# Will this change to a Trainium2 kernel pass its check?

The kernel runs 3 model parts in a row (glmedge, zamba, falcon3) on the 8 cores of one Trainium2 chip. It is written with Tile and Bass and kept as a source tree under src/, which a build step joins into one file. The check builds it, runs it in the instruction-level simulator with the race detector on, and compares the outputs with a reference. The source before the change passes.

## The change

~~~diff
--- a/src/common/stream.py
+++ b/src/common/stream.py
@@ -2,7 +2,7 @@
 from concourse import mybir
 from src.common.arena import Place
 from src.common.types import BF16, P
-DEPTH, RUN = 16, 2048
+DEPTH, RUN = 16, 512
 RATE = 220.0
 BEHIND = mybir.DependencyInfo(mybir.DependencyClass.Sync, mybir.DependencyReason.DATA)
 class Stream:
--- a/src/glmedge/plan.py
+++ b/src/glmedge/plan.py
@@ -12,7 +12,7 @@
 V, K_T, Q_T = Place("temp_b", 3840, 256, TILES), Place("temp_b", 4608), Place("temp_b", 5376, 512, 2)
 PROBS, PROBS_T, MIXED = Place("temp_b", 6400, 1536, 2), Place("temp_b", 9472, 1536, 2), Place("temp_b", 12544, 512, TILES)
 SILU, HID, HID_T = Place("temp_a", 0, 768, 2), Place("temp_a", 1536, 768, 2), Place("temp_a", 3072, 1536, 2)
-AT_ONCE = 12
+AT_ONCE = 16
 class Glmedge:
     def __init__(self, k):
         self.k, self.w = k, k.of(NAME)
@@ -57,8 +57,8 @@
             k.stream.load(tile, piece)
         for n, (tile, piece) in enumerate(in_turn(self.gate.loads(w["w_gate"]), self.up.loads(w["w_up"]))):
             if n < AT_ONCE:
-                k.stream.load(tile, piece, run=2 * HIDDEN)
+                k.stream.load(tile, piece)
             else:
-                k.stream.add("gate and up", tile, piece, run=2 * HIDDEN)
+                k.stream.add("gate and up", tile, piece)
         self.down.add("down", w["w_down"])
 
~~~

## Review

Nothing has been printed yet beyond the change, which lowers RUN in src/common/stream.py and raises AT_ONCE in src/glmedge/plan.py. What do DEPTH and RUN govern in the stream, and which waits does a load receive there?

~~~text
$ cat -n src/common/stream.py | sed -n '1,80p'
1	from collections import deque
2	from concourse import mybir
3	from src.common.arena import Place
4	from src.common.types import BF16, P
5	DEPTH, RUN = 16, 2048
6	RATE = 220.0
7	BEHIND = mybir.DependencyInfo(mybir.DependencyClass.Sync, mybir.DependencyReason.DATA)
8	class Stream:
9	    def __init__(self, k):
10	        self.k, self.turn, self.queue = k, 0, deque()
11	        self.ring = [k.tc.alloc_semaphore(f"stream_{n}") for n in range(DEPTH)]
12	        self.mark = None
13	    def load(self, tile, *pieces, run=RUN):
14	        sem = self.ring[self.turn % DEPTH]
15	        self.turn += 1
16	        with self.k.tc.tile_critical(name=f"load_{self.turn}", done={(sem, 16 * len(pieces)): [tile]}) as section:
17	            for dst, src in pieces:
18	                self.k.nc.sync.dma_start(dst, src, max_dma_last_dim=run).then_inc(sem, 16)
19	        return section
20	    def add(self, label, tile, *pieces, run=RUN):
21	        self.queue.append((label, tile, pieces, run))
22	    def _next(self):
23	        _, tile, pieces, run = self.queue.popleft()
24	        section = self.load(tile, *pieces, run=run)
25	        if self.mark:
26	            self.k.tc.add_manual_dep(section, self.mark.ins.name, BEHIND, reason="the stream follows PE")
27	        return sum(dst.nbytes() for dst, _ in pieces)
28	    def flow(self):
29	        while True:
30	            yield self._next() / RATE if self.queue else 500
31	    def need(self, label):
32	        while any(one[0] == label for one in self.queue):
33	            self._next()
34	class Weight:
35	    VIEWS = {"tile": "(n p) c -> p n c", "run": "(p n) c -> p n c", "pair": "(r p j) c -> p r j c"}
36	    def __init__(self, k, place, name, rows, columns, each, order="tile"):
37	        self.k, self.each, self.order, self.tiles = k, each, order, []
38	        for first in range(0, rows // P, each):
39	            at = Place(place.region, place.offset + first * columns * 2)
40	            self.tiles.append(k.arena.tile(at, [P, each, columns], BF16, f"{name}_{first}"))
41	    def loads(self, source):
42	        pairs = self.order == "pair"
43	        view = source.rearrange(self.VIEWS[self.order], p=P, **({"j": 2} if pairs else {}))
44	        step = self.each // 2 if pairs else self.each
45	        for i, tile in enumerate(self.tiles):
46	            to = tile[:].rearrange("p (r j) c -> p r j c", j=2) if pairs else tile[:]
47	            yield tile, (to, view[:, i * step : i * step + step])
48	    def add(self, label, source):
49	        for tile, piece in self.loads(source):
50	            self.k.stream.add(label, tile, piece)
51	    def __getitem__(self, at):
52	        n, columns = at if isinstance(at, tuple) else (at, slice(None))
53	        return self.tiles[n // self.each][:, n % self.each, columns]
54	def in_turn(*each):
55	    for loads in zip(*each):
56	        yield from loads
~~~

Nothing has been printed yet of src/glmedge/plan.py beyond the change, which drops run=2 * HIDDEN at two places there. Which tiles are loaded there, and at which places in memory?

~~~text
$ cat -n src/glmedge/plan.py | sed -n '1,70p'
1	from concourse import bass
2	from src.common.arena import Place
3	from src.common.stream import Weight, in_turn
4	from src.common.types import BF16, F32, KT, OWN, P, TILES, WIDTH
5	from src.glmedge.config import HIDDEN, NAME
6	WQ, WK, WV = Place("qkv", 0), Place("qkv", 8192), Place("qkv", 12288)
7	WO, GATE, UP, DOWN = Place("wo", 0), Place("gate_up", 0), Place("gate_up", 24576), Place("down", 0)
8	X, X_OWN = Place("down", 0, 4096, TILES), Place("zin", 32768)
9	COS, SIN, GAIN, GAIN_RAW = (Place("const", at) for at in (3456, 3648, 3840, 3904))
10	STATS, FACTORS = Place("temp_b", 14080, 32, 16), Place("const", 4064, 32, TILES)
11	QK, TURNED_QK, BY_COS, BY_SIN = (Place("temp_b", at) for at in (0, 1536, 2304, 3072))
12	V, K_T, Q_T = Place("temp_b", 3840, 256, TILES), Place("temp_b", 4608), Place("temp_b", 5376, 512, 2)
13	PROBS, PROBS_T, MIXED = Place("temp_b", 6400, 1536, 2), Place("temp_b", 9472, 1536, 2), Place("temp_b", 12544, 512, TILES)
14	SILU, HID, HID_T = Place("temp_a", 0, 768, 2), Place("temp_a", 1536, 768, 2), Place("temp_a", 3072, 1536, 2)
15	AT_ONCE = 12
16	class Glmedge:
17	    def __init__(self, k):
18	        self.k, self.w = k, k.of(NAME)
19	        tile = k.arena.tile
20	        self.x = [tile(X, [P, WIDTH], BF16, "x", i) for i in range(TILES)]
21	        self.x_own = tile(X_OWN, [P, TILES, OWN], BF16, "x_own")
22	        self.wq, self.wk, self.wv = (Weight(k, at, name, WIDTH, n, 8, "run") for at, name, n in ((WQ, "wq", 256), (WK, "wk", P), (WV, "wv", P)))
23	        self.wo = Weight(k, WO, "wo", WIDTH, OWN, 8)
24	        self.gate, self.up = (Weight(k, at, name, WIDTH, HIDDEN, 2, "pair") for at, name in ((GATE, "gate"), (UP, "up")))
25	        self.down = Weight(k, DOWN, "down", HIDDEN, WIDTH, 1)
26	        self.cos, self.sin = tile(COS, [P, TILES, 32], BF16, "cos"), tile(SIN, [P, TILES, 32], BF16, "sin")
27	        self.k_t = tile(K_T, [P, TILES * P], BF16, "k_t")
28	        self.v, self.x1, self.factor, self.qk, self.hid, self.hid_t = {}, {}, {}, {}, {}, {}
29	        self.rounded, self.x2, self.turned = {}, {}, []
30	    def stat(self, n, width=1, place=STATS):
31	        return self.k.arena.tile(place, [P, width], F32, "stat", n)
32	    def load_first(self):
33	        k, w = self.k, self.w
34	        load = lambda *args: k.stream.load(*args, run=4096)
35	        load(self.x[0], (self.x[0][:], w["x"][:P, :]))
36	        raw = k.arena.tile(GAIN_RAW, [P, KT], BF16, "gain_raw")
37	        self.gain = k.arena.tile(GAIN, [P, KT], F32, "gain")
38	        load(raw, (raw[:], w["g_a"].rearrange("(p n) -> p n", p=P)))
39	        k.nc.vector.tensor_copy(self.gain[:], raw[:])
40	        first, second = zip(*(tuple(weight.loads(w[name])) for weight, name in ((self.wq, "w_q"), (self.wk, "w_k"), (self.wv, "w_v"))))
41	        for tile, piece in first:
42	            load(tile, piece)
43	        load(self.x[1], (self.x[1][:], w["x"][P : 2 * P, :]))
44	        for tile, piece in second:
45	            load(tile, piece)
46	        for tile, name in ((self.cos, "cos"), (self.sin, "sin")):
47	            load(tile, (tile[:], w[name].rearrange("(i p) c -> p i c", p=P)))
48	        load(self.x[2], (self.x[2][:], w["x"][2 * P :, :]))
49	    def load_vectors(self):
50	        self.k.vectors.pair("g_m", self.w["g_m"])
51	    def load_own(self):
52	        own = self.w["x"][:, bass.ds(self.k.early_rank * OWN, OWN)].rearrange("(i p) c -> p i c", p=P)
53	        self.k.nc.gpsimd.dma_start(self.x_own[:], own)
54	    def load_rest(self):
55	        k, w = self.k, self.w
56	        for tile, piece in self.wo.loads(w["w_o"]):
57	            k.stream.load(tile, piece)
58	        for n, (tile, piece) in enumerate(in_turn(self.gate.loads(w["w_gate"]), self.up.loads(w["w_up"]))):
59	            if n < AT_ONCE:
60	                k.stream.load(tile, piece, run=2 * HIDDEN)
61	            else:
62	                k.stream.add("gate and up", tile, piece, run=2 * HIDDEN)
63	        self.down.add("down", w["w_down"])
~~~

Lines 20-33 of src/common/stream.py show a queue drained by flow and need. Which files of src/ call the stream's load, add, flow, need and mark, or name RUN, AT_ONCE, DEPTH and max_dma_last_dim?

~~~text
$ grep -rnE 'stream|RUN\b|AT_ONCE|DEPTH|max_dma_last_dim|load_rest|load_first' src
src/schedule.py:11:    g.load_first()
src/schedule.py:12:    g.load_rest()
src/schedule.py:47:    k.stream.need("gate and up")
src/schedule.py:58:        k.stream.need("down")
src/schedule.py:99:        k.stream.need("states")
src/schedule.py:102:        k.stream.need("values")
src/schedule.py:106:            k.stream.need("out")
src/schedule.py:112:        k.stream.need("gate")
src/common/stream.py:5:DEPTH, RUN = 16, 2048
src/common/stream.py:11:        self.ring = [k.tc.alloc_semaphore(f"stream_{n}") for n in range(DEPTH)]
src/common/stream.py:13:    def load(self, tile, *pieces, run=RUN):
src/common/stream.py:14:        sem = self.ring[self.turn % DEPTH]
src/common/stream.py:18:                self.k.nc.sync.dma_start(dst, src, max_dma_last_dim=run).then_inc(sem, 16)
src/common/stream.py:20:    def add(self, label, tile, *pieces, run=RUN):
src/common/stream.py:26:            self.k.tc.add_manual_dep(section, self.mark.ins.name, BEHIND, reason="the stream follows PE")
src/common/stream.py:50:            self.k.stream.add(label, tile, piece)
src/common/weave.py:19:        self.clock, self.stream = 0, None
src/common/weave.py:28:            self.stream.pass_time(ns)
src/common/kernel.py:5:from src.common.stream import Stream
src/common/kernel.py:18:        self.stream = Stream(self)
src/common/kernel.py:19:        self.loom.stream = Side(self.stream.flow(), 26000)
src/zamba/inproj.py:30:        k.stream.mark = nc.tensor.matmul(z.steps[i], k.exchange.operand(i, n), z.wdt[:, n, :], start=n == 0, stop=n == KT - 1)
src/zamba/inproj.py:33:        k.stream.mark = nc.tensor.matmul(bank[:, :P], z.wbc[:, n, :], k.exchange.operand(i, n), start=n == 0, stop=n == KT - 1)
src/zamba/inproj.py:42:            k.stream.mark = k.nc.tensor.matmul(to, w, k.exchange.operand(i, n), start=n == 0, stop=n == KT - 1)
src/zamba/inproj.py:50:        k.stream.mark = k.nc.tensor.matmul(to, k.exchange.operand(i, n), z.wz[n], start=n == 0, stop=n == KT - 1)
src/zamba/plan.py:3:from src.common.stream import Weight
src/zamba/plan.py:64:        k, w, add = self.k, self.w, self.k.stream.add
src/zamba/out.py:23:            k.stream.mark = nc.tensor.matmul(bank[:], mix_t[:, m, :], w, start=m == 0, stop=m == 3)
src/glmedge/mlp.py:21:                k.stream.mark = nc.tensor.matmul(to[:, :HALF], x, w[n, at], start=n == 0, stop=n == KT - 1)
src/glmedge/mlp.py:44:                k.stream.mark = nc.tensor.matmul(bank[:], g.hid_t[i][:, m, :], w, start=m == 0, stop=m == BLOCKS - 1)
src/glmedge/plan.py:3:from src.common.stream import Weight, in_turn
src/glmedge/plan.py:15:AT_ONCE = 12
src/glmedge/plan.py:32:    def load_first(self):
src/glmedge/plan.py:34:        load = lambda *args: k.stream.load(*args, run=4096)
src/glmedge/plan.py:54:    def load_rest(self):
src/glmedge/plan.py:57:            k.stream.load(tile, piece)
src/glmedge/plan.py:59:            if n < AT_ONCE:
src/glmedge/plan.py:60:                k.stream.load(tile, piece, run=2 * HIDDEN)
src/glmedge/plan.py:62:                k.stream.add("gate and up", tile, piece, run=2 * HIDDEN)
src/glmedge/wo.py:8:        k.stream.mark = nc.tensor.matmul(bank[:, :OWN], mixed, g.wo[n], start=n == 0, stop=n == KT - 1)
(47 lines in all)
~~~

Lines 5-14 of src/glmedge/plan.py place GATE and UP in the region gate_up and wo in the region wo. Which lines in src/ set those regions, and which other tiles lie in them?

~~~text
$ grep -rnE 'gate_up|"wo"|"down"|"qkv"|HIDDEN|WIDTH =|WIDTH,.*=' src
src/schedule.py:48:    loom.weave(mlp.gate_up(k, g, 0, (0, 1)), second, last)
src/schedule.py:57:            loom.weave(mlp.gate_up(k, g, i + 1, (0,)), keys_0, *sides)
src/schedule.py:58:        k.stream.need("down")
src/schedule.py:64:            loom.weave(mlp.gate_up(k, g, i + 1, (1,)), keys_0, *sides)
src/common/arena.py:5:    "gate_up": 49152,
src/common/arena.py:6:    "down": 24576,
src/common/arena.py:7:    "qkv": 16384,
src/common/arena.py:8:    "wo": 8192,
src/common/types.py:9:WIDTH = 2048
src/zamba/plan.py:6:WZ, WVAL, WBC, WDT, WO = Place("zin", 0), Place("zin", 16384), Place("zin", 32768), Place("zin", 36864), Place("qkv", 0)
src/glmedge/config.py:5:HIDDEN = 768
src/glmedge/mlp.py:6:from src.glmedge.config import EPS, HIDDEN
src/glmedge/mlp.py:8:HALF, BLOCKS = HIDDEN // 2, HIDDEN // P
src/glmedge/mlp.py:13:def gate_up(k, g, i, halves):
src/glmedge/mlp.py:15:    banks = [k.arena.pair("gate_up") for _ in halves]
src/glmedge/mlp.py:40:        for c, (bank, copy) in enumerate(zip(k.arena.pair("down"), (nc.scalar.copy, nc.vector.tensor_copy))):
src/glmedge/plan.py:5:from src.glmedge.config import HIDDEN, NAME
src/glmedge/plan.py:6:WQ, WK, WV = Place("qkv", 0), Place("qkv", 8192), Place("qkv", 12288)
src/glmedge/plan.py:7:WO, GATE, UP, DOWN = Place("wo", 0), Place("gate_up", 0), Place("gate_up", 24576), Place("down", 0)
src/glmedge/plan.py:8:X, X_OWN = Place("down", 0, 4096, TILES), Place("zin", 32768)
src/glmedge/plan.py:23:        self.wo = Weight(k, WO, "wo", WIDTH, OWN, 8)
src/glmedge/plan.py:24:        self.gate, self.up = (Weight(k, at, name, WIDTH, HIDDEN, 2, "pair") for at, name in ((GATE, "gate"), (UP, "up")))
src/glmedge/plan.py:25:        self.down = Weight(k, DOWN, "down", HIDDEN, WIDTH, 1)
src/glmedge/plan.py:60:                k.stream.load(tile, piece, run=2 * HIDDEN)
src/glmedge/plan.py:62:                k.stream.add("gate and up", tile, piece, run=2 * HIDDEN)
src/glmedge/plan.py:63:        self.down.add("down", w["w_down"])
src/glmedge/wo.py:5:    bank = k.arena.wide("wo") if side else k.arena.pair("wo")[0]
src/glmedge/qkv.py:5:    bank, _ = k.arena.pair("qkv")
src/falcon3/plan.py:5:WQ, WK, WV, WO = Place("gate_up", 0), Place("gate_up", 16384), Place("gate_up", 24576), Place("gate_up", 32768)
src/falcon3/plan.py:6:VALUES, KEYS_T = Place("down", 0), (Place("wo", 0), Place("down", 16384))
~~~

Line 12 of src/schedule.py places load_rest directly after load_first, and line 47 drains gate and up. What is issued between them, and what precedes the reads of gate and up?

~~~text
$ cat -n src/schedule.py | sed -n '1,70p'
1	from concourse import mybir
2	from src.common.weave import Side, drain
3	from src.falcon3 import chain as falcon3_chain, keys, rope as falcon3_rope
4	from src.falcon3.plan import Falcon3
5	from src.glmedge import attention, finish as glmedge_finish, mlp, prologue, qkv, wo
6	from src.glmedge.plan import Glmedge
7	from src.zamba import chain, finish as zamba_finish, inproj, out
8	from src.zamba.plan import Zamba
9	ENGINES = {getattr(mybir.EngineType, name) for name in ("PE", "Activation", "DVE", "Pool", "SP")}
10	def loads(k, g, z, f):
11	    g.load_first()
12	    g.load_rest()
13	    for layer in (g, z, f):
14	        layer.load_vectors()
15	def attention_part(k, g):
16	    loom, due = k.loom, k.exchange.due
17	    loom.weave(prologue.first_norm(k, g, 0))
18	    attend = []
19	    for i in range(3):
20	        norm = Side(prologue.first_norm(k, g, i + 1) if i < 2 else iter(()))
21	        loom.weave(qkv.project(k, g, i), norm, *attend)
22	        drain(norm)
23	        if i == 0:
24	            g.load_own()
25	            k.vectors.load()
26	        attend.append(Side(attention.attend(k, g, i)))
27	    loom.until(lambda: attend[1].done, *attend)
28	    loom.reach(due["a", 0], *attend)
29	    k.vectors.turn()
30	    loom.weave(wo.attention_out(k, g, 0), attend[2])
31	    norm = Side(wo.second_norm(k, g, 0))
32	    loom.until(lambda: norm.done, norm, attend[2])
33	    loom.reach(due["a", 1], attend[2])
34	    loom.weave(wo.attention_out(k, g, 1), attend[2])
35	    norm = Side(wo.second_norm(k, g, 1))
36	    loom.until(lambda: norm.done and attend[2].done, norm, attend[2])
37	    def last_tile():
38	        yield k.exchange.left(("a", 2))
39	        yield from wo.attention_out(k, g, 2, side=True)
40	        yield from wo.second_norm(k, g, 2)
41	        yield from mlp.factor(k, g, 2)
42	    return Side(last_tile())
43	def mlp_part(k, g, z, f, last):
44	    loom = k.loom
45	    first, second = Side(mlp.factor(k, g, 0)), Side(mlp.factor(k, g, 1))
46	    loom.until(lambda: first.done, first, last)
47	    k.stream.need("gate and up")
48	    loom.weave(mlp.gate_up(k, g, 0, (0, 1)), second, last)
49	    k.read_rank()
50	    z.load_weights()
51	    loom.until(lambda: last.done and second.done, second, last)
52	    z.make_constants()
53	    f.make_constants()
54	    sides, keys_0 = [], Side(keys.turn_keys(k, f, 0), 8000)
55	    for i in range(3):
56	        if i < 2:
57	            loom.weave(mlp.gate_up(k, g, i + 1, (0,)), keys_0, *sides)
58	        k.stream.need("down")
59	        loom.weave(mlp.turn_hidden(k, g, i, 0))
60	        loom.weave(mlp.turn_hidden(k, g, i, 1))
61	        loom.weave(mlp.down(k, g, i), *sides)
62	        sides.append(Side(finished(k, g, z, i), 3000 if i < 2 else 0))
63	        if i < 2:
64	            loom.weave(mlp.gate_up(k, g, i + 1, (1,)), keys_0, *sides)
65	    drain(keys_0)
66	    return sides
67	def finished(k, g, z, i):
68	    end = glmedge_finish.finish(k, g, i)
69	    for wait in end:
70	        yield wait
~~~

Lines 11-12 and 47-48 of src/schedule.py answer: loads come first, need precedes mlp.gate_up. The hazards are split DMAs and their counts, descriptor limits and queue order. Lines 13-19 of src/common/stream.py pass run as max_dma_last_dim and count 16 per piece. What do the docs say of that argument, its unit and the shapes it refuses?

~~~text
$ grep -rnE 'MAX_DMA_LAST_DIM|dma_last_dim|too many descriptors|descriptors per|16,?384|65,?535|last dim' docs
(library or docs, not printed)
~~~

The grep over docs/ did not show the unit of max_dma_last_dim; it pointed to docs/trainium-docs/engines/05-dma-engines.md lines 156-165 on descriptor limits. How many descriptors may one load give an engine, and what happens when a queue's ring is full?

~~~text
$ cat -n docs/trainium-docs/engines/05-dma-engines.md | sed -n '120,182p'
(library or docs, not printed)
~~~

Lines 156-163 of 05-dma-engines.md answer for trn2: a DMA started from nc.sync or nc.scalar cannot finish if any engine it uses is given over 65,535 descriptors for reads or for writes, with the semaphore's own descriptor counted in; what a full ring does stays open. Lines 7-8 of src/glmedge/plan.py put X and DOWN both at offset 0 of region down. New hazard: with gate and up out of the queue, down loads come first. When does the stream release a load?

~~~text
$ cat -n src/common/weave.py | sed -n '1,80p'
1	COLUMNS_PER_NS = 1.5
2	class Side:
3	    def __init__(self, steps, wait=0):
4	        self.steps, self.wait, self.done = steps, wait, False
5	    def pass_time(self, ns):
6	        self.wait -= ns
7	        while not self.done and self.wait <= 0:
8	            wait = next(self.steps, None)
9	            self.done, self.wait = wait is None, wait or 0
10	    def drain(self):
11	        for _ in self.steps:
12	            pass
13	        self.done = True
14	def drain(*sides):
15	    for side in sides:
16	        side.drain()
17	class Loom:
18	    def __init__(self):
19	        self.clock, self.stream = 0, None
20	    def _pass_time(self, ns, sides):
21	        self.clock += ns
22	        for side in sides:
23	            side.pass_time(ns)
24	    def weave(self, main, *sides):
25	        for columns in main:
26	            ns = columns / COLUMNS_PER_NS
27	            self._pass_time(ns, sides)
28	            self.stream.pass_time(ns)
29	    def until(self, ready, *sides):
30	        while not ready():
31	            self._pass_time(250, sides)
32	    def reach(self, time, *sides):
33	        self.until(lambda: self.clock >= time, *sides)
~~~

Lines 25-28 of weave.py, with line 19 of kernel.py, answer: stream time passes in weave only, and flow's first load follows 26000 ns of it. Which steps of the prologue read x, and how many columns do they yield?

~~~text
$ cat -n src/glmedge/prologue.py | sed -n '1,60p'
1	from src.common.norms import rstd, sum_squares
2	from src.common.residual import PARTIAL
3	from src.common.transposes import turn
4	from src.common.types import ACT, ALU, BF16, KT, P, WIDTH
5	from src.glmedge.config import EPS
6	def first_norm(k, g, i):
7	    if i:
8	        factor(k, g, i)
9	        yield 2200
10	    nc = k.nc
11	    for half in range(2):
12	        bank = k.arena.single("x_t", BF16)[:].rearrange("p (n f) -> p n f", n=8)
13	        turn(nc, k.consts, bank, [g.x[i][:, n::KT] for n in range(8 * half, 8 * half + 8)])
14	        gain = g.gain[:, 8 * half : 8 * half + 8]
15	        out = k.exchange.b[i][:, 4 * half : 4 * half + 4, : 2 * P].rearrange("p r (j f) -> p r j f", j=2)
16	        if half:
17	            for n in range(8):
18	                nc.scalar.activation(out[:, n // 2, n % 2], bank[:, n], ACT.Copy, scale=gain[:, n : n + 1])
19	        else:
20	            spread = gain.rearrange("p (r j) -> p r j", j=2).unsqueeze(3).to_broadcast([P, 4, 2, P])
21	            nc.vector.tensor_tensor(out, bank.rearrange("p (r j) f -> p r j f", j=2), spread, ALU.mult)
22	        yield 8 * P
23	    if i == 0:
24	        factor(k, g, i)
25	def factor(k, g, i):
26	    total = g.factor[i] = g.stat(i)
27	    junk = k.arena.tile(PARTIAL, [P, WIDTH], BF16, "squares", i)
28	    sum_squares(k.nc, total[:], g.x[i][:], junk[:])
29	    rstd(k, total[:], total[:], WIDTH, EPS)
~~~

Lines 11-28 of prologue.py answer: first_norm(0) yields 2048 columns; x is read in the norms, at lines 13 and 28. How many columns does qkv.project yield?

~~~text
$ cat -n src/glmedge/qkv.py | sed -n '1,60p'
1	from src.common.types import ACT, BF16, F32, KT, P
2	from src.glmedge.plan import QK, V
3	def project(k, g, i):
4	    nc = k.nc
5	    bank, _ = k.arena.pair("qkv")
6	    for n in range(KT):
7	        x = k.exchange.operand(i, n)
8	        for at, w in ((slice(0, 256), g.wq), (slice(256, 384), g.wk), (slice(384, 512), g.wv)):
9	            first, last = n == 0 and at.start == 0, n == KT - 1 and at.stop == 512
10	            k.stream.mark = nc.tensor.matmul(bank[:, at], x, w[n], start=first, stop=last, skip_group_check=True)
11	        yield 512
12	    g.qk[i] = k.arena.tile(QK, [P, 384], F32, "qk", i)
13	    nc.scalar.activation(g.qk[i][:], bank[:, :384], ACT.Copy, scale=g.factor[i][:])
14	    g.v[i] = k.arena.tile(V, [P, P], BF16, "v", i)
15	    nc.vector.tensor_scalar_mul(g.v[i][:], bank[:, 384:512], g.factor[i][:])
~~~

Lines 6-11 of qkv.py answer: 8192 per project, so with the 2048 of the prologue three projects end at 26624 / 1.5 = 17749 ns, below 26000. Lines 5-6 of src/falcon3/plan.py, shown by the grep, place falcon3's WQ, WK, WV and WO in gate_up, VALUES in down and KEYS_T in wo and down. What follows line 66 of src/schedule.py, and where are falcon3 loads queued?

~~~text
$ cat -n src/schedule.py | sed -n '66,135p'
66	    return sides
67	def finished(k, g, z, i):
68	    end = glmedge_finish.finish(k, g, i)
69	    for wait in end:
70	        yield wait
71	        if i in g.turned:
72	            break
73	    yield 6000 if i else 2000
74	    yield from inproj.factors(k, z, i)
75	    yield 1000
76	    yield from end
77	def zamba_part(k, g, z, f, sides):
78	    loom = k.loom
79	    z.start()
80	    turned = Side(keys.turn_keys(k, f, 1))
81	    ends, before = [turned], None
82	    def first_output():
83	        end = zamba_finish.finish(k, z, 0, g.x2[0])
84	        for wait in end:
85	            if 0 in z.x3:
86	                break
87	            yield wait
88	        yield 3000
89	        while not turned.done:
90	            yield 500
91	        decode = falcon3_chain.decode(k, f, z.x3[0])
92	        yield next(decode)
93	        yield next(decode)
94	        yield from end
95	        yield from decode
96	    for i in range(3):
97	        loom.until(lambda: i in z.row, *sides, *ends)
98	        rest = sides + ends
99	        k.stream.need("states")
100	        loom.weave(inproj.project_steps_and_states(k, z, i), *filter(None, [before]), *rest)
101	        first = Side(chain.decays_and_links(k, z, i))
102	        k.stream.need("values")
103	        loom.weave(inproj.project_values(k, z, i, (0, 1)), *filter(None, [before]), first, *rest)
104	        if before:
105	            loom.until(lambda: before.done, before, first, *rest)
106	            k.stream.need("out")
107	            loom.weave(out.project_out(k, z, i - 1), first, *rest)
108	            ends.append(Side(first_output() if i == 1 else zamba_finish.finish(k, z, i - 1, g.x2[i - 1])))
109	            rest = sides + ends
110	        loom.weave(inproj.project_values(k, z, i, (2, 3)), first, *rest)
111	        before = Side(chain.values_and_mix(k, z, i))
112	        k.stream.need("gate")
113	        loom.weave(inproj.project_gate(k, z, i), first, before, *rest)
114	        loom.until(lambda: first.done, first, before, *rest)
115	    loom.until(lambda: before.done, before, *ends)
116	    loom.weave(out.project_out(k, z, 2), *ends)
117	    ends.append(Side(zamba_finish.finish(k, z, 2, g.x2[2])))
118	    loom.until(lambda: all(side.done for side in sides + ends), *sides, *ends)
119	def run(k):
120	    g, z, f = Glmedge(k), Zamba(k), Falcon3(k)
121	    with k.tc.manual_schedule(engines=ENGINES):
122	        loads(k, g, z, f)
123	        sides = mlp_part(k, g, z, f, attention_part(k, g))
124	        f.load_weights()
125	        falcon3_rope.spread_zero(k, f)
126	        zamba_part(k, g, z, f, sides)
~~~

Line 124 of src/schedule.py answers: f.load_weights is called after mlp_part, so after the last mlp.gate_up and mlp.down. How many columns does attention_out yield, so does flow start before line 47?

~~~text
$ cat -n src/glmedge/wo.py | sed -n '1,45p'
1	from src.common.residual import X1, X2, send_turned
2	from src.common.types import ALU, BF16, F32, KT, OWN, P
3	def attention_out(k, g, i, side=False):
4	    nc = k.nc
5	    bank = k.arena.wide("wo") if side else k.arena.pair("wo")[0]
6	    for n in range(KT):
7	        mixed = k.exchange.a[i][:, n // 2, n % 2 * P : n % 2 * P + P]
8	        k.stream.mark = nc.tensor.matmul(bank[:, :OWN], mixed, g.wo[n], start=n == 0, stop=n == KT - 1)
9	        if not side:
10	            yield OWN
11	    rounded = k.arena.tile(X2, [P, OWN], BF16, "x1_bf16", i)
12	    nc.vector.tensor_tensor(rounded[:], bank[:, :OWN], g.x_own[:, i, :], ALU.add)
13	    g.rounded[i] = rounded
14	    g.x1[i] = k.arena.tile(X1, [P, OWN], F32, "x1", i)
15	    nc.vector.tensor_tensor(g.x1[i][:], bank[:, :OWN], g.x_own[:, i, :], ALU.add)
16	def second_norm(k, g, i):
17	    yield 900
18	    send_turned(k, i, g.rounded[i], k.vectors.own("g_m"))
~~~

Lines 10 of wo.py, 22 of prologue.py and 11 of qkv.py answer: 2048 + 3 x 8192 + 2 x 4096 = 34816 columns, 23211 ns, below 26000 before line 47. The docs did not show the unit of max_dma_last_dim, so a refusal of the cut shapes stays open. Reuse of bytes and queue order were worked through; the descriptor count was not computed. Does the check confirm that the changed kernel passes?

## Verdict

1. The change cuts default loads into runs of 512 and issues gate and up in load_rest. 16 pieces exist: WIDTH / P / 2 = 2048 / 128 / 2 = 8 per weight. AT_ONCE 16 leaves none for the queue.
2. Before, four pieces left at need, schedule.py line 47, behind mark. Woven columns before it are 2048 + 3 x 8192 + 2 x 4096 = 34816, over 1.5 gives 23211 ns, under 26000, so flow released nothing earlier. Load order and ring turns stay the same.
3. Bytes: gate and up are the first tenants found in gate_up; f.load_weights is called at schedule.py line 124, after the last mlp.gate_up. The mark dependency protected no earlier tenant that was found.
4. down reuses X, but x is read in the norms, the last of them first_norm(2), before flow starts; that order is unchanged.
5. Cut runs: then_inc stays 16 per piece, and descriptors likely stay below 65,535 per engine. Whether a cut shape is refused stays open, likely not.
6. The last risk weighs most; the outcome is likely a pass.

Forecast: passes.

## The check

~~~text
tile_stack_glmedge_zamba_falcon3.py: 47 modules, 1494 lines
Relative error of output 0 in the simulator: 4.297e-03
Relative error of output 1 in the simulator: 6.472e-03
Relative error of output 2 in the simulator: 7.220e-03
1 passed
~~~

## What the pass rests on

The check passed with relative errors 4.297e-03, 6.472e-03 and 7.220e-03, so no shape was refused. With gate and up gone from the queue, the 26000 of kernel.py line 19 keeps the down loads behind the reads of x in the order written. What do the docs say of tiles placed with offset on shared bytes?

~~~text
$ grep -rnE 'offset=|released|release|same bytes|share bytes|overlap' docs/trainium-docs/programming-models/02-tile.md
(library or docs, not printed)
~~~

Line 48 of 02-tile.md answers: where pool.tile places tiles with offset=, Tile holds a tile's first write until every tile written before it on those bytes is past its last use. The full done count then weighs most. Does the race detector treat part of a DMA's increments as completion?

~~~text
$ grep -rnE '(RaceCondition|race detector|SemaphoreRace).*(DMA|partial|increment|value|count)|(simulator|CoreSim).*(partial|one at a time|all 16|at once)' docs/trainium-docs
(library or docs, not printed)
~~~

Which lines of the stubs in lib/ say how the simulator credits a wait that is met by part of a DMA's count?

~~~text
$ grep -rnE '[Rr]ace|vector clock|partial|increment' lib/concourse/bass_interp_rust.pyi
(library or docs, not printed)
~~~

Lines 827-829 of lib/concourse/bass_interp_rust.pyi describe a flag for a packet whose final descriptor raises the DMA's semaphore for its engine; they do not say how the detector credits a part of the count. Listing the tile at count 1, with the full count kept for sharing, takes the guard away. Does the check then report a race?

Line 16 of src/common/stream.py lists the loaded tile as finished at 16 times the number of pieces, which is reached when each engine's share of the cut DMA has landed. That count guards the reads of gate, up and the other loaded tiles against loads still in flight. With the tile listed at 1, a reader may start after one engine's increment while the other shares are being written. The full count stays listed with no tile, so the sharing of the ring semaphores is untouched. The kernel should likely fail with a data race between a load and a reader.

~~~diff
--- a/src/common/stream.py
+++ b/src/common/stream.py
@@ -13,7 +13,7 @@
     def load(self, tile, *pieces, run=RUN):
         sem = self.ring[self.turn % DEPTH]
         self.turn += 1
-        with self.k.tc.tile_critical(name=f"load_{self.turn}", done={(sem, 16 * len(pieces)): [tile]}) as section:
+        with self.k.tc.tile_critical(name=f"load_{self.turn}", done={(sem, 16 * len(pieces)): [], (sem, 1): [tile]}) as section:
             for dst, src in pieces:
                 self.k.nc.sync.dma_start(dst, src, max_dma_last_dim=run).then_inc(sem, 16)
         return section
~~~

The build should accept the kernel; the run should stop with RaceCondition, a data race between a stream load on the SP queue and the first reader of a loaded tile, likely x_0 or gain_raw.

~~~text
tile_stack_glmedge_zamba_falcon3.py: 47 modules, 1494 lines
E   concourse.bass_interp.WorkerRaceCondition: Worker process crashed during simulation: 1 (exit code 1), 2 (exit code 1), 3 (exit code 1), 4 (exit code 1), 5 (exit code 1), 6 (exit code 1), 7 (exit code 1), 8 (exit code 1)
E   Worker 1 raised bass_rust.SemaphoreRace: PE (I-5005) waits for semaphore $125 stream_0 >= 1, which can be met part-way through SP (I-176) (incremented it to 16): on hardware the wait may pass before all of it has landed.
E   (The other workers' errors are in this exception's `raised`, and on stderr.)
1 failed
~~~

## Why

In the changed kernel, which passed, Stream.load in src/common/stream.py still lists each tile as done at 16 times its number of pieces on a ring semaphore. With the tile listed at 1 instead, the check failed: PE waited for stream_0 >= 1, which SP's I-176, incrementing it to 16, could meet part-way. A count of 16 on stream_0 fits the first stream load, x_0, whose run of 4096 the change leaves alone. So that run shows the guard at work, but isolates neither the four gate and up loads moved earlier nor RUN at 512.

The forecast of that run slipped on the kind of failure: it named a data race between a load and a reader, but worker 1 raised SemaphoreRace, about PE's wait.

In these runs, stream tiles listed at the full count of their pieces held, and tiles listed at 1 failed.

Read before the verdict: src/common/stream.py:1-80, src/glmedge/plan.py:1-70, src/schedule.py:1-70, docs/trainium-docs/engines/05-dma-engines.md:120-182, src/common/weave.py:1-80, src/glmedge/prologue.py:1-60, src/glmedge/qkv.py:1-60, src/schedule.py:66-135, src/glmedge/wo.py:1-45.
